# Will this change to a Trainium2 kernel pass its check?

The kernel runs 3 model parts in a row (qformer, siglip, santa) on the 8 cores of one Trainium2 chip. It is written with Tile and Bass and kept as a source tree under src/, which a build step joins into one file. The check builds it, runs it in the instruction-level simulator with the race detector on, and compares the outputs with a reference. The source before the change passes.

## The change

~~~diff
--- a/src/common/arena.py
+++ b/src/common/arena.py
@@ -2,7 +2,7 @@
 BF16, F32 = mybir.dt.bfloat16, mybir.dt.float32
 ZONES = {
     "const": 5120,
-    "vec": 23552,
+    "vec": 26624,
     "act": 21760,
     "a0": 22528,
     "a1": 22528,
--- a/src/common/matmul.py
+++ b/src/common/matmul.py
@@ -15,6 +15,13 @@
         rows = slice(base, base + in_.shape[0])
         ins = s.kit.pe.transpose(out, in_, s.kit.consts.eye[rows, rows])
     return s.mark("pe", ins)
+def columns(s, bank, pieces, out):
+    kit = s.kit
+    for col, first, row in pieces:
+        spot = kit.f32(bank)[first : first + row.shape[1], col : col + 1]
+        ins = kit.pe.matmul(spot, row, kit.consts.ones[:, 0:1], start=True, stop=True)
+    made = s.mark("pe", ins)
+    return copy(s, "dve", out[:, :], kit.f32(bank)[:, : out.shape[1]], [made])
 def add_col(s, engine, out, in_, col, after=(), scale=None):
     if engine == "act":
         return s.op("act", after, s.kit.act.activation, out, in_, ACT.Identity, bias=col)
--- a/src/common/order.py
+++ b/src/common/order.py
@@ -1,7 +1,7 @@
 from contextlib import contextmanager
 ENGINES = ("pe", "act", "dve", "pool")
-RING = 4
-VECTORS = 5
+RING = 8
+VECTORS = 4
 class Lines:
     def __init__(self, tc):
         names = [*ENGINES, *(f"load{k}" for k in range(RING)), *(f"vec{k}" for k in range(VECTORS))]
--- a/src/qformer/close.py
+++ b/src/qformer/close.py
@@ -53,7 +53,7 @@
         flipped = flips(s, [(spots[t], plan.xn[:, 3 * i + t :: K]) for t in range(3)], ready)
         for t in range(3):
             k = slice(3 * i + t, 3 * i + t + 1)
-            gain, bias = columns[:, 0, k], columns[:, 1, k]
+            gain, bias = columns[:, k], columns[:, slice(K + k.start, K + k.stop)]
             marks.append(affine_col(s, engine, out[:, 3 * i + t, :], spots[t], gain, bias, [flipped]))
     return marks
 
--- a/src/qformer/cross.py
+++ b/src/qformer/cross.py
@@ -8,8 +8,8 @@
     s.wait("pe", *normed)
     for at, cols in ((out[:, 0:128], A), (out[LOW, 128:256], B)):
         done = chain(s, at, [(plan.w_cq[:, t, cols], plan.x1T[:, t, :]) for t in range(c.TILES)])
-    a = add_col(s, "dve", plan.cq_a[:, :], out[:, 0:128], plan.b_cq[:, 0:1], [done], scale=c.SCALE)
-    return a, add_col(s, "dve", plan.cq_b[:, :], out[LOW, 128:256], plan.b_cq[LOW, 1:2], scale=c.SCALE)
+    a = add_col(s, "dve", plan.cq_a[:, :], out[:, 0:128], plan.cols_cross[:, 0:1], [done], scale=c.SCALE)
+    return a, add_col(s, "dve", plan.cq_b[:, :], out[LOW, 128:256], plan.cols_cross[LOW, 1:2], scale=c.SCALE)
 def head(plan, h):
     if h < 2:
         at = slice(h * 64, (h + 1) * 64)
--- a/src/qformer/layer.py
+++ b/src/qformer/layer.py
@@ -1,14 +1,16 @@
 from src.common.exchange import gather, scatter
 from src.common.matmul import preload, warm
 from src.common.order import section
-from src.qformer import close, cross, fold, mlp, selfattn, source
+from src.qformer import close, cross, fold, mlp, scalars, selfattn, source
 from src.siglip import config as after
 ROWS = "R p n -> S p R n"
 FIRST = (6, 1)
 def self_attention(kit, plan, wires):
     consts = kit.consts
     with section(kit, "self_attention") as s:
-        warm(s, 9, 7)
+        warm(s, 7, 7)
+        scalars.self_attention(s, plan, 6)
+        warm(s, 2, 7)
         turned = selfattn.turn(s, plan)
         scores, v_0, v_1 = selfattn.project(s, plan, turned)
         evacs = [source.turn(s, plan, 0, 2, "act")]
@@ -33,20 +35,24 @@
         s.banks([mixed[1]], 1)
         s.keep([marks[2]], plan.xs, plan.x, plan.xqT, plan.xsT, plan.w_q, plan.w_k, plan.w_v)
         s.keep([marks[2]], plan.q_a, plan.q_b, plan.k_a, plan.k_b)
-        s.keep([marks[2]], plan.v, plan.p, plan.pT, plan.b_q, plan.b_k, plan.b_v)
-        s.rest(plan.mem, plan.memT, *plan.soft.tensors, consts.eye, consts.zeros)
+        s.keep([marks[2]], plan.v, plan.p, plan.pT)
+        s.rest(plan.mem, plan.memT, plan.cols_self, *plan.soft.tensors, consts.eye, consts.zeros, consts.ones)
     wires.post("mix1", [gather(plan.all1[:, :, :], plan.mix1[:, :], ROWS)])
 def source_keys(kit, plan, wires, stream):
     with section(kit, "source_keys") as s:
         started = close.residual(s, FIRST, plan.b_o, plan.x)
+        biased = scalars.source(s, plan, 3)
         a = source.keys(s, plan, 2)
-        s.op("pool", (), kit.pool.tensor_copy, plan.norm_a[:, :, :], plan.norm_a16[:, :, :])
         gate = s.gate(a)
+        normed = scalars.first_norm(s, plan, 7)
         s.keep([a], plan.ck_a)
         s.banks([a], 2)
-        s.keep([started], plan.x, plan.b_o, kit.consts.eye, kit.consts.ones)
+        s.banks([biased], 3)
+        s.banks([normed], 7)
+        s.keep([started], plan.x, plan.b_o, kit.consts.eye)
+        s.keep([normed], kit.consts.ones)
         s.banks([started], *FIRST)
-        s.rest(plan.memT, plan.w_ck, plan.b_ck, plan.norm_a, plan.norm_a16)
+        s.rest(plan.memT, plan.w_ck, plan.cols_source)
     stream.batch("vec1", gate)
     wires.swap("keys a", source.swap(plan, "keys a"))
 def first_close(kit, plan, wires, stream):
@@ -59,8 +65,11 @@
         projected = close.project(s, plan, FIRST, plan.mixT, plan.w_o)
         gate = s.gate(projected[1])
         evac = []
-        fill = lambda: evac.append(source.third_head(s, plan, 4, paired))
-        normed = close.norm(s, plan, FIRST, (0, 3), projected, plan.x1T, plan.norm_a, fill)
+        def fill():
+            evac.append(source.third_head(s, plan, 4, paired))
+            evac.append(scalars.cross(s, plan, 7))
+        normed = close.norm(s, plan, FIRST, (0, 3), projected, plan.x1T, plan.cols_a, fill)
+        s.banks(evac[1:], 7)
         out = evac[0]()
         s.keep(out[:1], plan.ck_b)
         s.keep(out[1:], plan.v_2)
@@ -69,8 +78,8 @@
         s.banks([normed[2]], 0)
         s.banks([normed[5]], 3)
         s.banks([normed[2], normed[5]], *FIRST)
-        s.rest(plan.mixT, plan.xn, plan.w_o, plan.w_ck, plan.w_cv, plan.w_2, plan.memT, plan.b_ck)
-        s.rest(plan.norm_a, *plan.stats.tensors, kit.consts.eye, kit.consts.power)
+        s.rest(plan.mixT, plan.xn, plan.w_o, plan.w_ck, plan.w_cv, plan.w_2, plan.memT, plan.cols_source)
+        s.rest(plan.cols_a, *plan.stats.tensors, kit.consts.eye, kit.consts.power, kit.consts.ones)
     stream.batch("vec2", gate)
     wires.swap("keys b", source.swap(plan, "keys b"))
 SCORES = (4, 5, 6, 7, 0, 1)
@@ -94,12 +103,11 @@
         s.keep([asked[1]], plan.cq_a, plan.cq_b)
         s.keep(exps, plan.cp, plan.soft.sm)
         s.keep([exps[1], tops[1]], plan.soft.nb)
-        s.rest(plan.x1T, plan.w_cq, plan.b_cq, plan.ck_a, plan.v_2, plan.w_cv, plan.memT, kit.consts.eye)
+        s.rest(plan.x1T, plan.w_cq, plan.cols_cross, plan.ck_a, plan.v_2, plan.w_cv, plan.memT, kit.consts.eye)
     wires.swap("values", source.swap(plan, "values"))
     return exps
 def cross_attention(kit, plan, wires, stream):
     with section(kit, "cross_attention") as s:
-        s.op("pool", (), kit.pool.tensor_copy, plan.norm_c[:, :, :], plan.norm_c16[:, :, :])
         scored = cross.scores(s, plan, SCORES, (2,), ())
         gate = s.gate(scored[1])
         exps = [cross.exponentials(s, plan, 1, SCORES, ())]
@@ -113,7 +121,7 @@
         third = cross.turn(s, plan, 2, 4, cross.spread(s, plan, 2, exps[1]))
         turned.append(third("dve"))
         marks.append(cross.mix(s, plan, CROSS_MIX, 2, turned[2]))
-        mixed = selfattn.finish_mix(s, CROSS_MIX, marks, plan.b_cv, plan.mix2)
+        mixed = selfattn.finish_mix(s, CROSS_MIX, marks, plan.cols_cross[:, 2:4], plan.mix2)
         preload(s, kit.ACT.Gelu_apprx_tanh)
         s.keep(mixed, plan.mix2)
         s.banks([mixed[0]], 5)
@@ -124,7 +132,7 @@
         s.banks([turned[2]], 4)
         s.keep([scored[1]], plan.cq_b, plan.ck_b)
         s.keep([marks[2]], plan.cv, plan.cpT)
-        s.rest(plan.cp, plan.b_cv, plan.norm_c, plan.norm_c16)
+        s.rest(plan.cp, plan.cols_cross)
         s.rest(*plan.soft.tensors, kit.consts.eye, kit.consts.zeros, kit.consts.spill)
     stream.batch("w_up", gate)
     wires.post("mix2", [gather(plan.all2[:, :, :], plan.mix2[:, :], ROWS)])
@@ -134,6 +142,7 @@
         close.residual_turned(s, rows, plan.b_co, plan.x1T)
         pack.turn(s, 2)
         mlp.start(s, plan, sums)
+        s.wait("pe", scalars.second_norm(s, plan, 3))
         warmed = warm(s, 7, 3)
         picked = close.pick(s, plan, plan.all2)
         gate = s.gate(picked[0])
@@ -145,7 +154,7 @@
         projected = close.project(s, plan, rows, plan.mixT, plan.w_co)
         gate = s.gate(projected[1])
         s.keep(projected, plan.w_co)
-        normed = close.norm(s, plan, rows, (2, 3), projected, plan.x2T, plan.norm_c, lambda: warm(s, 10, 5))
+        normed = close.norm(s, plan, rows, (2, 3), projected, plan.x2T, plan.cols_c, lambda: warm(s, 10, 5))
         hid = [mlp.up(s, plan, pack, 0, banks[0], normed), mlp.up(s, plan, pack, 1, banks[1])]
         mlp.residual(s, plan, sums)
         for m in range(2, 6):
@@ -160,7 +169,7 @@
         s.banks([out[1]], 7)
         s.banks([hid[5]], 5, 6, 0, 1, 3)
         s.rest(plan.x2T, plan.mixT, plan.xn, plan.w_up, plan.w_down, plan.hid)
-        s.rest(pack.cols, plan.norm_c, *plan.stats.tensors, consts.eye, consts.power, consts.eye4, consts.zeros, consts.spill)
+        s.rest(pack.cols, plan.cols_c, *plan.stats.tensors, consts.eye, consts.power, consts.eye4, consts.zeros, consts.spill)
         s.banks([hid[5]], 2)
     stream.batch("w_o a of siglip", gate)
     wires.post("parts", [scatter(plan.parts[:, :], plan.part[:, :], "R (S r) n -> S (R r) n")])
--- a/src/qformer/loads.py
+++ b/src/qformer/loads.py
@@ -1,38 +1,28 @@
-from src.common.stream import by_blocks, by_rows, column, row
+from src.common.stream import by_blocks, by_rows, row
 from src.qformer import config as c
 def early_vectors(kit, plan):
     ins = kit.ins
-    heads = lambda name, low=(0, 64): head_columns(getattr(plan, name), ins["qformer_" + name], low)
-    b_o = row(plan.b_o, ins["qformer_b_o"])
-    return [*heads("b_k", (0,)), *heads("b_q", (0,))], heads("b_v"), [*heads("b_ck"), b_o, *columns(ins, plan.norm_a16, "a")]
+    rows = lambda *names: [row(getattr(plan, name), ins["qformer_" + name]) for name in names]
+    return rows("b_k", "b_q", "b_v"), rows("b_o", "b_ck", "g_a", "b_a")
 def source(kit, plan):
     ins = kit.ins
     load = lambda order, name: order(name, getattr(plan, name), ins["qformer_" + name])
-    mem = ins["qformer_mem"]
     yield "x", plan.xs, [(plan.xs[:, :, :], ins["qformer_x"].rearrange("(i p) n -> p i n", p=128))]
     yield from (load(by_blocks, name) for name in ("w_k", "w_q", "w_v"))
-    yield "mem", plan.mem, [(plan.mem[:, i, :], mem[i * 128 : (i + 1) * 128, :]) for i in range(4)]
+    yield load(by_blocks, "mem")
     yield load(by_blocks, "w_ck")
     yield "w_o", plan.w_o, mix_rows(plan.w_o, ins["qformer_w_o"])
     yield load(by_blocks, "w_cv")
     yield load(by_blocks, "w_cq")
-    cols = [part for name in ("b_cq", "b_cv") for part in head_columns(getattr(plan, name), ins["qformer_" + name])]
-    yield "vec1", None, cols
+    yield "vec1", None, [row(getattr(plan, name), ins["qformer_" + name]) for name in ("b_cq", "b_cv")]
     yield "w_co", plan.w_co, mix_rows(plan.w_co, ins["qformer_w_co"])
     yield load(by_blocks, "w_up")
     yield load(by_rows, "w_down")
 def late_vectors(kit, plan, pack):
     ins = kit.ins
     yield from pack.load_flat("b_up", ins["qformer_b_up"])
-    for name in ("b_co", "b_down", "g_m", "b_m"):
+    for name in ("b_co", "b_down", "g_m", "b_m", "g_c", "b_c"):
         yield row(getattr(plan, name), ins["qformer_" + name])
-    yield from columns(ins, plan.norm_c16, "c")
-def head_columns(tensor, src, low=(0, 64)):
-    third = [(tensor, tensor[h : h + 64, 1:2], src[128:192].unsqueeze(1)) for h in low]
-    return [(tensor, tensor[:, 0:1], src[0:128].unsqueeze(1)), *third]
-def columns(ins, tensor, name):
-    for i, kind in enumerate("gb"):
-        yield column(tensor, tensor[:, i, :], ins[f"qformer_{kind}_{name}"])
 def mix_rows(dst, src):
     grouped = src.rearrange("(g j) n -> j g n", j=c.COLS)
     pairs = src.rearrange("(j h r) n -> h r j n", h=2, r=c.COLS)
--- a/src/qformer/plan.py
+++ b/src/qformer/plan.py
@@ -91,15 +91,14 @@
         }
     def vectors(self, kit):
         row = lambda n: ([1, n], BF16)
-        items = dict.fromkeys(("b_q", "b_k", "b_v", "b_cq", "b_ck", "b_cv"), ([128, 2], BF16))
-        items |= {name: row(c.DIM) for name in ("b_o", "b_co", "b_down")}
-        items |= dict.fromkeys(("norm_a16", "norm_c16"), ([128, 2, c.TILES], BF16))
-        items |= dict.fromkeys(("norm_a", "norm_c"), ([128, 2, c.TILES], F32))
+        items = {name: row(c.COLS) for name in ("b_q", "b_k", "b_v", "b_cq", "b_ck", "b_cv")}
+        items |= {name: row(c.DIM) for name in ("b_o", "b_co", "b_down", "g_a", "b_a", "g_c", "b_c")}
+        items |= {f"cols_{name}": ([128, n], F32) for name, n in (("self", 6), ("source", 2), ("a", 12), ("cross", 4), ("c", 12))}
         items |= dict.fromkeys(("g_m", "b_m"), ([32, c.DIM], BF16))
         at = 0
         for name, tensor in kit.line_up("vec", items, at).items():
             setattr(self, name, tensor)
-        at = 6 * 32 + 3 * 2 * c.DIM + 2 * 32 + 2 * 64 + 2 * 2 * c.DIM
+        at = 6 * 384 + 7 * 2 * c.DIM + 3 * 32 + 2 * 64 + 2 * 2 * c.DIM
         self.soft = Soft(kit, "qs", "vec", at, 128, 12)
         self.stats = Stats(kit, "qn", "vec", at + Soft.size(12), 128, 3)
         self.end = at + Soft.size(12) + Stats.size(3)
--- /dev/null
+++ b/src/qformer/scalars.py
@@ -0,0 +1,31 @@
+from src.common.matmul import columns
+from src.qformer import config as c
+def heads(*rows):
+    pieces = []
+    for i, row in enumerate(rows):
+        third = row[:, 128:192]
+        pieces += [(2 * i, 0, row[:, 0:128]), (2 * i + 1, 0, third), (2 * i + 1, 64, third)]
+    return pieces
+def norm(gain, bias):
+    return [(i * c.TILES + k, 0, row[:, k :: c.TILES]) for i, row in enumerate((gain, bias)) for k in range(c.TILES)]
+def self_attention(s, plan, bank):
+    done = columns(s, bank, heads(plan.b_q, plan.b_k, plan.b_v), plan.cols_self)
+    s.keep([done], plan.b_q, plan.b_k, plan.b_v)
+    return done
+def source(s, plan, bank):
+    done = columns(s, bank, heads(plan.b_ck), plan.cols_source)
+    s.keep([done], plan.b_ck)
+    return done
+def first_norm(s, plan, bank):
+    done = columns(s, bank, norm(plan.g_a, plan.b_a), plan.cols_a)
+    s.keep([done], plan.g_a, plan.b_a, plan.cols_a)
+    return done
+def cross(s, plan, bank):
+    done = columns(s, bank, heads(plan.b_cq, plan.b_cv), plan.cols_cross)
+    s.keep([done], plan.b_cq, plan.b_cv, plan.cols_cross)
+    return done
+def second_norm(s, plan, bank):
+    done = columns(s, bank, norm(plan.g_c, plan.b_c), plan.cols_c)
+    s.keep([done], plan.g_c, plan.b_c, plan.cols_c)
+    return done
+
--- a/src/qformer/selfattn.py
+++ b/src/qformer/selfattn.py
@@ -28,10 +28,10 @@
     xq, _ = pick(s, plan, turned)
     columns(q[:, 0:128], plan.w_q, A, plan.xqT, after=[xq])
     q_done = columns(q[LOW, 128:256], plan.w_q, B, plan.xqT)
-    k_a_out = add_col(s, "act", plan.k_a[:, :], k_a, plan.b_k[:, 0:1], [k_a_done])
-    k_b_out = add_col(s, "act", plan.k_b[:, :], k_b, plan.b_k[LOW, 1:2], [k_b_done])
-    add_col(s, "dve", plan.q_a[:, :], q[:, 0:128], plan.b_q[:, 0:1], [q_done], scale=c.SCALE)
-    q_out = add_col(s, "dve", plan.q_b[:, :], q[LOW, 128:256], plan.b_q[LOW, 1:2], scale=c.SCALE)
+    k_a_out = add_col(s, "act", plan.k_a[:, :], k_a, plan.cols_self[:, 2:3], [k_a_done])
+    k_b_out = add_col(s, "act", plan.k_b[:, :], k_b, plan.cols_self[LOW, 3:4], [k_b_done])
+    add_col(s, "dve", plan.q_a[:, :], q[:, 0:128], plan.cols_self[:, 0:1], [q_done], scale=c.SCALE)
+    q_out = add_col(s, "dve", plan.q_b[:, :], q[LOW, 128:256], plan.cols_self[LOW, 1:2], scale=c.SCALE)
     v = []
     for i in range(2):
         out = kit.f32(i)[:, 0:192]
@@ -68,7 +68,7 @@
             turned[h - 1] = copy(s, *turned[h - 1])
     turned[2] = copy(s, *turned[2])
     marks = [mix_head(s, MIX, plan.v, plan.pT, 2, h, [turned[h], *v_marks]) for h in range(3)]
-    return marks, turned, finish_mix(s, MIX, marks, plan.b_v, plan.mix1)
+    return marks, turned, finish_mix(s, MIX, marks, plan.cols_self[:, 4:6], plan.mix1)
 MIX = (6, 1)
 def mix_head(s, banks, v, p_turned, tiles, h, after):
     low, high = slice(0, 64), slice(64, 128)
--- a/src/qformer/source.py
+++ b/src/qformer/source.py
@@ -14,7 +14,7 @@
 def keys(s, plan, bank):
     out = s.kit.f32(bank)
     done = chain(s, out, [(plan.w_ck[:, t, 0:128], plan.memT[:, t, :]) for t in range(K)])
-    return add_col(s, "dve", plan.ck_a[:, 0, :], out, plan.b_ck[:, 0:1], [done])
+    return add_col(s, "dve", plan.ck_a[:, 0, :], out, plan.cols_source[:, 0:1], [done])
 def pair_weights(s, plan):
     pool = s.kit.pool
     s.op("pool", (), pool.tensor_copy, plan.w_2[:, :, 0:64], plan.w_ck[:, :, 128:192])
@@ -22,7 +22,7 @@
 def third_head(s, plan, bank, paired):
     out = s.kit.f32(bank)
     done = chain(s, out, [(plan.w_2[:, t, :], plan.memT[:, t, :]) for t in range(K)], [paired])
-    k_out = lambda: add_col(s, "act", plan.ck_b[:, 0, :], out[LOW, :], plan.b_ck[LOW, 1:2], [done])
+    k_out = lambda: add_col(s, "act", plan.ck_b[:, 0, :], out[LOW, :], plan.cols_source[LOW, 1:2], [done])
     return lambda: (k_out(), copy(s, "dve", plan.v_2[HIGH, :], out[HIGH, :], [done]))
 def turn_back(s, plan, bank):
     spots = s.kit.bf16(bank)[:, 0:256].rearrange("p (m n) -> p m n", m=4)
--- a/src/schedule.py
+++ b/src/schedule.py
@@ -65,7 +65,7 @@
         zeros = kit.consts.fill(s)
         kit.read_half("dve")
         read = s.op("dve", (), kit.dve.memset, three.own32[:, ds(kit.half["dve"], 1)], 0.0)
-        for line, loads in zip(("vec0", "vec3", "vec4"), early_vectors(kit, one)):
+        for line, loads in zip(("vec0", "vec3"), early_vectors(kit, one)):
             small(s, line, "act", loads)
         built = kit.consts.build(s)
         s.keep([preload(s, kit.ACT.Exp, [zeros])], kit.consts.spill)
~~~

## Review

The diff sets RING to 8 and VECTORS to 4 in src/common/order.py. How are lines, marks, waits and keeps built there?

~~~text
$ cat -n src/common/order.py | sed -n '1,80p'
1	from contextlib import contextmanager
2	ENGINES = ("pe", "act", "dve", "pool")
3	RING = 4
4	VECTORS = 5
5	class Lines:
6	    def __init__(self, tc):
7	        names = [*ENGINES, *(f"load{k}" for k in range(RING)), *(f"vec{k}" for k in range(VECTORS))]
8	        self.semaphores = {name: tc.alloc_semaphore(name) for name in names}
9	        self.gate, self.opened = tc.alloc_semaphore("gate"), 0
10	def whole(tensor):
11	    return tensor[tuple(slice(None) for _ in tensor.shape)]
12	class Section:
13	    def __init__(self, kit, lines, done):
14	        self.kit, self.lines, self.done = kit, lines, done
15	        self.count, self.reached = {}, {}
16	        self.engines = {"pe": kit.pe, "act": kit.act, "dve": kit.dve, "pool": kit.pool, "sp": kit.sp}
17	    def mark(self, line, ins, by=1):
18	        ins.then_inc(self.lines[line], by)
19	        self.count[line] = self.count.get(line, 0) + by
20	        return line, self.count[line]
21	    def wait(self, engine, *marks):
22	        for mark in marks:
23	            line, n = mark
24	            if self.reached.get((engine, line), 0) < n:
25	                self.engines[engine].wait_ge(self.lines[line], n)
26	                self.reached[engine, line] = n
27	    def op(self, engine, after, call, *args, **kwargs):
28	        self.wait(engine, *after)
29	        return self.mark(engine, call(*args, **kwargs))
30	    def gate(self, *marks):
31	        self.wait("pool", *marks)
32	        lines = self.kit.lines
33	        self.kit.pool.nop().then_inc(lines.gate, 1)
34	        lines.opened += 1
35	        return lines.opened
36	    def keep(self, marks, *tensors):
37	        for line, n in marks:
38	            self.done.setdefault((self.lines[line], n), []).extend(whole(t) for t in tensors)
39	    def rest(self, *tensors):
40	        self.keep([*self.count.items()], *tensors)
41	    def banks(self, marks, *numbers):
42	        self.keep(marks, *(self.kit.arena.banks[k] for k in numbers))
43	@contextmanager
44	def section(kit, name):
45	    done = {}
46	    with kit.tc.tile_critical(name=name, done=done):
47	        s = Section(kit, kit.lines.semaphores, done)
48	        yield s
49	        s.rest()
~~~

The lines show each named line counted per section and gate counted across sections, keep tying tensors to a line and count, and rest to final counts of lines used. In the diff, schedule.py before the change zips three early groups onto vec0, vec3 and vec4 and issues them through small on act. How do Stream and small pick rings, lines and waits?

~~~text
$ cat -n src/common/stream.py | sed -n '1,43p'
1	from src.common.order import RING, section
2	class Stream:
3	    def __init__(self, kit, loads):
4	        self.kit, self.todo, self.turn = kit, list(loads), 0
5	    def batch(self, until, gate=None):
6	        kit = self.kit
7	        with section(kit, "stream") as s:
8	            if gate is not None:
9	                kit.sp.wait_ge(kit.lines.gate, gate)
10	            name, vectors = None, {}
11	            while name != until:
12	                name, tensor, parts = self.todo.pop(0)
13	                if name.startswith("vec"):
14	                    vectors.setdefault(name, []).extend(t for t, _, _ in parts)
15	                    for _, dst, src in parts:
16	                        s.mark(name, kit.sp.dma_start(dst, src), 16)
17	                    continue
18	                marks = []
19	                for dst, src in parts:
20	                    line = f"load{self.turn % RING}"
21	                    self.turn += 1
22	                    if s.count.get(line):
23	                        s.wait("sp", (line, s.count[line]))
24	                    marks.append(s.mark(line, kit.sp.dma_start(dst, src), 16))
25	                s.keep(marks, tensor)
26	            for line, tensors in vectors.items():
27	                s.keep([(line, s.count[line])], *unique(tensors))
28	def unique(tensors):
29	    return {id(tensor): tensor for tensor in tensors}.values()
30	def small(s, line, queue, loads):
31	    for _, dst, src in loads:
32	        mark = s.mark(line, s.engines[queue].dma_start(dst, src), 16)
33	    s.keep([mark], *unique(tensor for tensor, _, _ in loads))
34	def by_rows(name, tensor, src):
35	    return name, tensor, [(tensor[:, :, :], src.rearrange("(k p) n -> p k n", p=128))]
36	def by_blocks(name, tensor, src):
37	    return name, tensor, [(tensor[:, :, :], src.rearrange("(p k) n -> p k n", p=128))]
38	def column(tensor, dst, src):
39	    return tensor, dst, src.rearrange("(p k) -> p k", p=128)
40	def row(tensor, src, at=0):
41	    rows, n = tensor.shape[0], src.shape[0]
42	    src = src.unsqueeze(0)
43	    return tensor, tensor[:, at : at + n], src if rows == 1 else src.to_broadcast([rows, n])
~~~

stream.py rotates load lines by RING. What are the sections of layer.py as they stand before the change, with waits, keeps and banks?

~~~text
$ cat -n src/qformer/layer.py | sed -n '1,80p'
1	from src.common.exchange import gather, scatter
2	from src.common.matmul import preload, warm
3	from src.common.order import section
4	from src.qformer import close, cross, fold, mlp, selfattn, source
5	from src.siglip import config as after
6	ROWS = "R p n -> S p R n"
7	FIRST = (6, 1)
8	def self_attention(kit, plan, wires):
9	    consts = kit.consts
10	    with section(kit, "self_attention") as s:
11	        warm(s, 9, 7)
12	        turned = selfattn.turn(s, plan)
13	        scores, v_0, v_1 = selfattn.project(s, plan, turned)
14	        evacs = [source.turn(s, plan, 0, 2, "act")]
15	        exps, v_1 = selfattn.soften(s, plan, scores, v_1)
16	        def fill(h):
17	            if h == 0:
18	                evacs.append(source.turn_rest(s, plan, 0, 3, "dve"))
19	            if h == 2:
20	                evacs.append(source.turn(s, plan, 1, 7, "dve"))
21	        marks, _, mixed = selfattn.mix(s, plan, exps, (v_0, v_1), fill)
22	        out = [evac() for evac in evacs]
23	        later = [
24	            source.turn(s, plan, 2, 4, "act"),
25	            source.turn(s, plan, 3, 0, "dve"),
26	            source.turn_rest(s, plan, 2, 5, "act"),
27	        ]
28	        out += [evac() for evac in later]
29	        for mark, bank in zip(out, (2, 3, 7, 4, 0, 5)):
30	            s.banks([mark], bank)
31	        s.keep(mixed, plan.mix1)
32	        s.banks([mixed[0]], 6)
33	        s.banks([mixed[1]], 1)
34	        s.keep([marks[2]], plan.xs, plan.x, plan.xqT, plan.xsT, plan.w_q, plan.w_k, plan.w_v)
35	        s.keep([marks[2]], plan.q_a, plan.q_b, plan.k_a, plan.k_b)
36	        s.keep([marks[2]], plan.v, plan.p, plan.pT, plan.b_q, plan.b_k, plan.b_v)
37	        s.rest(plan.mem, plan.memT, *plan.soft.tensors, consts.eye, consts.zeros)
38	    wires.post("mix1", [gather(plan.all1[:, :, :], plan.mix1[:, :], ROWS)])
39	def source_keys(kit, plan, wires, stream):
40	    with section(kit, "source_keys") as s:
41	        started = close.residual(s, FIRST, plan.b_o, plan.x)
42	        a = source.keys(s, plan, 2)
43	        s.op("pool", (), kit.pool.tensor_copy, plan.norm_a[:, :, :], plan.norm_a16[:, :, :])
44	        gate = s.gate(a)
45	        s.keep([a], plan.ck_a)
46	        s.banks([a], 2)
47	        s.keep([started], plan.x, plan.b_o, kit.consts.eye, kit.consts.ones)
48	        s.banks([started], *FIRST)
49	        s.rest(plan.memT, plan.w_ck, plan.b_ck, plan.norm_a, plan.norm_a16)
50	    stream.batch("vec1", gate)
51	    wires.swap("keys a", source.swap(plan, "keys a"))
52	def first_close(kit, plan, wires, stream):
53	    with section(kit, "first_pick") as s:
54	        picked = close.pick(s, plan, plan.all1)
55	        s.keep(picked, plan.mixT)
56	        s.rest(plan.all1)
57	    with section(kit, "first_close") as s:
58	        paired = source.pair_weights(s, plan)
59	        projected = close.project(s, plan, FIRST, plan.mixT, plan.w_o)
60	        gate = s.gate(projected[1])
61	        evac = []
62	        fill = lambda: evac.append(source.third_head(s, plan, 4, paired))
63	        normed = close.norm(s, plan, FIRST, (0, 3), projected, plan.x1T, plan.norm_a, fill)
64	        out = evac[0]()
65	        s.keep(out[:1], plan.ck_b)
66	        s.keep(out[1:], plan.v_2)
67	        s.banks(out, 4)
68	        s.keep([normed[2], normed[5]], plan.x1T)
69	        s.banks([normed[2]], 0)
70	        s.banks([normed[5]], 3)
71	        s.banks([normed[2], normed[5]], *FIRST)
72	        s.rest(plan.mixT, plan.xn, plan.w_o, plan.w_ck, plan.w_cv, plan.w_2, plan.memT, plan.b_ck)
73	        s.rest(plan.norm_a, *plan.stats.tensors, kit.consts.eye, kit.consts.power)
74	    stream.batch("vec2", gate)
75	    wires.swap("keys b", source.swap(plan, "keys b"))
76	SCORES = (4, 5, 6, 7, 0, 1)
77	CROSS_MIX = (5, 6)
78	def cross_start(kit, plan, wires):
79	    with section(kit, "cross_start") as s:
80	        asked = cross.queries(s, plan, 2, ())
~~~

layer.py shows which banks its sections free, and in the diff cols tiles take over from the norm tiles and from the b_q, b_k, b_v, b_cq, b_ck and b_cv columns as operands. Open hazards are line reuse and act reads of cols_self. Which pages in docs/ describe tile_critical and its done argument?

~~~text
$ grep -rnE 'tile_critical|done=|[Ss]emaphore.*(limit|256|race)|KiB per partition|outstanding|start=True|same engine|in order' docs
(library or docs, not printed)
~~~

The grep pointed to docs/trainium-docs/programming-models/02-tile.md lines 118 to 180 for sections. What does done= order, how do counts begin, and what does a same-engine pair get?

~~~text
$ cat -n docs/trainium-docs/programming-models/02-tile.md | sed -n '116,182p'
(library or docs, not printed)
~~~

02-tile.md lines 147 and 157 say that the values of a semaphore listed in done= start at section entry and that its increments are held back for the count of the section before; line 174 excepts increments from other cores. By line 118 the instructions of one body get no waits against each other from Tile; by line 153 a body with done= does get waits for earlier work on its tensors. What are the waits of act, pe and dve in selfattn.py around turn and project, with their banks?

~~~text
$ cat -n src/qformer/selfattn.py | sed -n '1,80p'
1	from concourse.bass import ds
2	from src.common.matmul import add_col, chain, copy, flips
3	from src.common.softmax import expo, inverse, peak, share
4	from src.qformer import config as c
5	K = c.TILES
6	A, B = slice(0, 128), slice(128, 192)
7	LOW = slice(0, 64)
8	def turn(s, plan):
9	    marks = []
10	    for bank in (0, 1):
11	        tiles = s.kit.bf16(bank)[:, : 3 * 256]
12	        spots = tiles.rearrange("p (k i n) -> p k i n", k=3, i=2)
13	        flipped = flips(s, [(spots[:, k, i, :], plan.xs[:, i, 3 * bank + k :: K]) for k in range(3) for i in range(2)])
14	        out = plan.xsT[:, 3 * bank : 3 * bank + 3, :].rearrange("p k n -> p (k n)")
15	        marks.append(copy(s, "dve", out, tiles, [flipped]))
16	    return marks
17	def pick(s, plan, turned):
18	    half = s.kit.half["dve"]
19	    xq = copy(s, "dve", plan.xqT[:, :, :], plan.xsT[:, :, ds(half * c.HALF, c.HALF)], turned)
20	    return xq, copy(s, "dve", plan.x[:, :], plan.xs[:, ds(half, 1), :].squeeze(1))
21	def project(s, plan, turned):
22	    kit = s.kit
23	    q, k_a, k_b = kit.f32(2), kit.f32(3)[:, 0:256], kit.f32(4)[LOW, 0:256]
24	    def columns(out, w, cols, x, **more):
25	        return chain(s, out, [(w[:, t, cols], x[:, t, :]) for t in range(K)], **more)
26	    k_a_done = columns(k_a, plan.w_k, A, plan.xsT, each=[turned[0]] * 3 + [turned[1]] * 3)
27	    k_b_done = columns(k_b, plan.w_k, B, plan.xsT)
28	    xq, _ = pick(s, plan, turned)
29	    columns(q[:, 0:128], plan.w_q, A, plan.xqT, after=[xq])
30	    q_done = columns(q[LOW, 128:256], plan.w_q, B, plan.xqT)
31	    k_a_out = add_col(s, "act", plan.k_a[:, :], k_a, plan.b_k[:, 0:1], [k_a_done])
32	    k_b_out = add_col(s, "act", plan.k_b[:, :], k_b, plan.b_k[LOW, 1:2], [k_b_done])
33	    add_col(s, "dve", plan.q_a[:, :], q[:, 0:128], plan.b_q[:, 0:1], [q_done], scale=c.SCALE)
34	    q_out = add_col(s, "dve", plan.q_b[:, :], q[LOW, 128:256], plan.b_q[LOW, 1:2], scale=c.SCALE)
35	    v = []
36	    for i in range(2):
37	        out = kit.f32(i)[:, 0:192]
38	        done = chain(s, out, [(plan.xsT[:, t, i * 128 : (i + 1) * 128], plan.w_v[:, t, :]) for t in range(K)])
39	        v.append((out, done))
40	        if i == 0:
41	            scores = score(s, plan, q_out, k_a_out, k_b_out)
42	    v_0 = copy(s, "dve", plan.v[:, 0, :], v[0][0], [v[0][1]])
43	    return scores, v_0, v[1]
44	def score(s, plan, q, k_a, k_b):
45	    out = [s.kit.f32(bank)[:, 0:256] for bank in (5, 6, 7)]
46	    parts = (slice(0, 64), slice(64, 128))
47	    marks = [chain(s, out[h], [(plan.q_a[at, :], plan.k_a[at, :])], [q, k_a]) for h, at in enumerate(parts)]
48	    marks.append(chain(s, out[2], [(plan.q_b[:, :], plan.k_b[:, :])], [k_b]))
49	    return [*zip(out, marks)]
50	def soften(s, plan, scores, v_1):
51	    soft, p = plan.soft, plan.p
52	    tops = [peak(s, soft, slice(h, h + 1), scores[h][0], [scores[h][1]]) for h in range(3)]
53	    exps = [expo(s, soft, h, p[:, h, :], scores[h][0], [tops[h]]) for h in range(3)]
54	    v_out = copy(s, "act", plan.v[:, 1, :], v_1[0], [v_1[1]])
55	    return exps, v_out
56	def mix(s, plan, exps, v_marks, fill):
57	    kit, soft, p = s.kit, plan.soft, plan.p
58	    banks, engines, turned = (4, 0, 5), ("dve", "dve", "act"), []
59	    for h in range(3):
60	        done = inverse(s, soft, slice(h, h + 1), [exps[h]])
61	        shared = share(s, "dve", soft, h, p[:, h, :], [done])
62	        tiles = kit.bf16(banks[h])[:, 0:256]
63	        moves = [(tiles[:, kt * 128 : (kt + 1) * 128], p[:, h, kt * 128 : (kt + 1) * 128]) for kt in range(2)]
64	        flipped = flips(s, moves, [shared])
65	        fill(h)
66	        turned.append((engines[h], plan.pT[:, 2 * h : 2 * h + 2, :].rearrange("p k n -> p (k n)"), tiles, [flipped]))
67	        if h:
68	            turned[h - 1] = copy(s, *turned[h - 1])
69	    turned[2] = copy(s, *turned[2])
70	    marks = [mix_head(s, MIX, plan.v, plan.pT, 2, h, [turned[h], *v_marks]) for h in range(3)]
71	    return marks, turned, finish_mix(s, MIX, marks, plan.b_v, plan.mix1)
72	MIX = (6, 1)
73	def mix_head(s, banks, v, p_turned, tiles, h, after):
74	    low, high = slice(0, 64), slice(64, 128)
75	    first, second = s.kit.f32(banks[0]), s.kit.f32(banks[1])
76	    whole = [(first[(low, high)[h], 0:128], slice(0, 128))] if h < 2 else [(second[low, 0:64], low), (second[high, 0:64], high)]
77	    s.wait("pe", *after)
78	    for spot, positions in whole:
79	        done = chain(s, spot, [(v[:, t, h * 64 : (h + 1) * 64], p_turned[:, tiles * h + t, positions]) for t in range(tiles)])
80	    return done
~~~

selfattn.py lines 26 to 41 chain act and pe behind turned dve marks. The project function passes k_a_done to act. What are the waits of chain, copy, warm, add_col, flips and affine_col in src/common/matmul.py?

~~~text
$ cat -n src/common/matmul.py | sed -n '1,42p'
1	from concourse import mybir
2	ALU = mybir.AluOpType
3	ACT = mybir.ActivationFunctionType
4	def chain(s, out, pairs, after=(), start=True, stop=True, each=None):
5	    s.wait("pe", *after)
6	    last = len(pairs) - 1
7	    for i, (lhs_t, rhs) in enumerate(pairs):
8	        if each:
9	            s.wait("pe", each[i])
10	        ins = s.kit.pe.matmul(out, lhs_t, rhs, start=start and i == 0, stop=stop and i == last)
11	    return s.mark("pe", ins)
12	def flips(s, moves, after=(), base=0):
13	    s.wait("pe", *after)
14	    for out, in_ in moves:
15	        rows = slice(base, base + in_.shape[0])
16	        ins = s.kit.pe.transpose(out, in_, s.kit.consts.eye[rows, rows])
17	    return s.mark("pe", ins)
18	def add_col(s, engine, out, in_, col, after=(), scale=None):
19	    if engine == "act":
20	        return s.op("act", after, s.kit.act.activation, out, in_, ACT.Identity, bias=col)
21	    call = s.engines[engine].tensor_scalar
22	    if scale is None:
23	        return s.op(engine, after, call, out, in_, col, None, ALU.add)
24	    return s.op(engine, after, call, out, in_, col, scale, ALU.add, ALU.mult)
25	def preload(s, func, after=()):
26	    spill = s.kit.consts.spill[:, :]
27	    return s.op("act", after, s.kit.act.activation, spill, s.kit.consts.zeros[:, 0:1], func)
28	def warm(s, n, bank):
29	    kit = s.kit
30	    for _ in range(n):
31	        ins = kit.pe.matmul(kit.f32(bank), kit.consts.zeros[:, :128], kit.consts.zeros[:, :], start=True, stop=True)
32	    return s.mark("pe", ins)
33	def affine_col(s, engine, out, in_, gain, bias, after=()):
34	    if engine == "act":
35	        return s.op("act", after, s.kit.act.activation, out, in_, ACT.Identity, bias=bias, scale=gain)
36	    return s.op(engine, after, s.engines[engine].tensor_scalar, out, in_, gain, bias, ALU.mult, ALU.add)
37	def copy(s, engine, out, in_, after=(), scale=None):
38	    if scale is not None and engine != "act":
39	        return s.op(engine, after, s.engines[engine].tensor_scalar, out, in_, scale, None, ALU.mult)
40	    if engine == "act":
41	        return s.op("act", after, s.kit.act.activation, out, in_, ACT.Copy, scale=1.0 if scale is None else scale)
42	    return s.op(engine, after, s.engines[engine].tensor_copy, out, in_)
~~~

The read of matmul.py showed add_col passing the column as bias or scalar with no wait of its own. pick passes dve marks back to dve, while source_keys passes none to keys for cols_source. By 02-tile.md line 118 Tile leaves the instructions of a body without waits against each other, also on a single engine. The earlier docs grep pointed to docs/trainium-docs/engines/02-vector-engine.md lines 333 to 355 for overlap of vector instructions. What do the docs say of one engine reading its own write?

~~~text
$ grep -rnE '[Rr]ace detector|race_detector|RaceCondition|read-after-write|RAW\b|own (earlier )?(write|result)|same[- ]engine (RAW|hazard|depend)' docs/trainium-docs
(library or docs, not printed)
~~~

The docs grep pointed to docs/trainium-docs/engines/02-vector-engine.md line 325 on a scalar read right after its write on DVE. What does that page say of that pair?

~~~text
$ cat -n docs/trainium-docs/engines/02-vector-engine.md | sed -n '319,331p'
(library or docs, not printed)
~~~

In src/qformer/source.py, does keys wait on anything besides its own PE chain before reading the bias column on DVE?

~~~text
$ cat -n src/qformer/source.py | sed -n '1,42p'
1	from src.common.matmul import add_col, chain, copy, flips
2	from src.qformer import config as c
3	K = c.SOURCE_TILES
4	LOW, HIGH = slice(0, 64), slice(64, 128)
5	def turn(s, plan, m, bank, engine, after=()):
6	    spots = s.kit.bf16(bank).rearrange("p (k n) -> p k n", k=8)
7	    flipped = flips(s, [(spots[:, k, :], plan.mem[:, m, k::K]) for k in range(8)], after)
8	    return lambda: copy(s, engine, plan.memT[:, 0:8, m * 128 : (m + 1) * 128], spots, [flipped])
9	def turn_rest(s, plan, m, bank, engine, after=()):
10	    spots = s.kit.bf16(bank)[:, : 6 * 128].rearrange("p (k n) -> p k n", k=3)
11	    moves = [(spots[:, k, i * 128 : (i + 1) * 128], plan.mem[:, m + i, 8 + k :: K]) for i in range(2) for k in range(3)]
12	    flipped = flips(s, moves, after)
13	    return lambda: copy(s, engine, plan.memT[:, 8:11, m * 128 : (m + 2) * 128], spots, [flipped])
14	def keys(s, plan, bank):
15	    out = s.kit.f32(bank)
16	    done = chain(s, out, [(plan.w_ck[:, t, 0:128], plan.memT[:, t, :]) for t in range(K)])
17	    return add_col(s, "dve", plan.ck_a[:, 0, :], out, plan.b_ck[:, 0:1], [done])
18	def pair_weights(s, plan):
19	    pool = s.kit.pool
20	    s.op("pool", (), pool.tensor_copy, plan.w_2[:, :, 0:64], plan.w_ck[:, :, 128:192])
21	    return s.op("pool", (), pool.tensor_copy, plan.w_2[:, :, 64:128], plan.w_cv[:, :, 128:192])
22	def third_head(s, plan, bank, paired):
23	    out = s.kit.f32(bank)
24	    done = chain(s, out, [(plan.w_2[:, t, :], plan.memT[:, t, :]) for t in range(K)], [paired])
25	    k_out = lambda: add_col(s, "act", plan.ck_b[:, 0, :], out[LOW, :], plan.b_ck[LOW, 1:2], [done])
26	    return lambda: (k_out(), copy(s, "dve", plan.v_2[HIGH, :], out[HIGH, :], [done]))
27	def turn_back(s, plan, bank):
28	    spots = s.kit.bf16(bank)[:, 0:256].rearrange("p (m n) -> p m n", m=4)
29	    flipped = flips(s, [(spots[:, m, :], plan.v_2[HIGH, m * 128 : (m + 1) * 128]) for m in range(4)], base=64)
30	    return copy(s, "act", plan.cv[:, 0:4, 128:192], spots, [flipped])
31	def values(s, plan, m, bank, engine):
32	    out = s.kit.f32(bank)
33	    for i in range(2):
34	        at = slice((m + i) * 128, (m + i + 1) * 128)
35	        done = chain(s, out[:, i * 128 : (i + 1) * 128], [(plan.memT[:, t, at], plan.w_cv[:, t, 0:128]) for t in range(K)])
36	    spots = out[:, 0:256].rearrange("p (i n) -> p i n", i=2)
37	    return lambda: copy(s, engine, plan.cv[:, m : m + 2, 0:128], spots, [done])
38	def swap(plan, name):
39	    if name == "values":
40	        return [(plan.cv[:, 4:8, :], plan.cv[:, 0:4, :])]
41	    keys = plan.ck_a if name == "keys a" else plan.ck_b
42	    return [(keys[:, 1, :], keys[:, 0, :])]
~~~

source.py lines 14 to 17 show that keys passes add_col no mark besides that of its PE chain, and 02-vector-engine.md line 325 reports stale reads, measured on trn2 in the default relaxed ordering mode, for pairs of consecutive DVE instructions without a semaphore, one of them a fresh tensor_reduce result read as a per-partition scalar. The question for the run: does the detector report the cols_source pair?

## Verdict

1. The change loads biases as rows, transposes them by one-row PE matmuls and copies PSUM to cols_ tiles on DVE inside the sections.
2. RING and vec lines: stream.py 22 and 23 wait before a load line is used again in one batch, while vec loads share their line without a wait; across sections Tile holds back this core's increments of a listed semaphore for the earlier count (02-tile.md 157 and 174). The two early groups fit vec0 and vec3. No fault was found.
3. self_attention: k_a_done waits for turned DVE marks issued after the columns copy, and q_done for xq (selfattn.py 26 to 30), so cols_self is ordered. cols_a, cols_cross and cols_c cross sections under done keys.
4. source_keys: DVE copies bank 3 into cols_source, then keys has DVE read cols_source[:, 0:1]. Formerly a DMA, ordered by Tile, wrote b_ck. Now keys waits for its PE chain, which waits for no DVE mark in the printed lines (source.py 14 to 17, matmul.py 4 to 11), and biased is not passed. Tile adds no wait between two instructions of the same body (02-tile.md 118), and 02-vector-engine.md 325 reports stale reads for a similar pair of consecutive DVE instructions without a semaphore, measured on trn2 in the default relaxed ordering mode. This weighs most: likely a data race.

Forecast: data race.

## The check

~~~text
tile_stack_qformer_siglip_santa.py: 40 modules, 1817 lines
E   concourse.bass_interp.WorkerRaceCondition: Worker process crashed during simulation: 1 (exit code 1), 2 (exit code 1), 3 (exit code 1), 4 (exit code 1), 5 (exit code 1), 6 (exit code 1), 7 (exit code 1), 8 (exit code 1)
E   Worker 1 raised bass_rust.RaceCondition: Single-core race (core 0)
E   READ(timed_kernel/cols_source_167) without proper synchronization with prior op WRITE(timed_kernel/cols_source_167) which is DVE instruction #33, but this READ is only synchronized with DVE instructions through #32.
E   Prior Instruction I-554 : DVE TensorCopy wait:S[dve]>=32 out=[dt.float32@timed_kernel/cols_source_167_set:[[2, 128], [1, 2]]] in=[dt.float32@bank3_set:[[512, 128], [1, 2]]]  update:S[dve]++1 layer=timed_kernel
E   Current Instruction I-567 : DVE TensorScalarPtr wait:S[DMAHOSTGEN0_88]>=16 out=[dt.bfloat16@timed_kernel/ck_a_130_set:[[1024, 128], [1, 512]]] in=[dt.float32@bank2_set:[[512, 128], [1, 512]], dt.float32@timed_kernel/cols_source_167_set:[[2, 128], [1, 1]]] op0=AluOpType.add reverse0=False op1=AluOpType.bypass reverse1=False apply_transpose=False is_tensor_scalar_addr=False is_scalar_tensor_tensor=False is_tensor_tensor_scan=False negate_second_output=False  update:S[dve]++1 layer=timed_kernel
E   Prior WRITE AP: PhysicalAccessPattern(ap=[[2, 128], [1, 2]], offset=0, dtype=dt.float32, dynamic_ap_info=None, memref='timed_kernel/cols_source_167', memsetref='timed_kernel/cols_source_167_set', shape_register=None, bass_ap=None)
E   Current READ AP: PhysicalAccessPattern(ap=[[2, 128], [1, 1]], offset=0, dtype=dt.float32, dynamic_ap_info=None, memref='timed_kernel/cols_source_167', memsetref='timed_kernel/cols_source_167_set', shape_register=None, bass_ap=None)
E   Shadow view of prior WRITE:321
E   Shadow view of current READ:371
E   Prior Instruction Traceback:
E     File "test_sim_stack_qformer_siglip_santa.py", line 1161, in test_tile_stack_qformer_siglip_santa
E       _rtest()
E     File "test_sim_stack_qformer_siglip_santa.py", line 867, in test_tile_stack_qformer_siglip_santa
E       _ret = tile_stack_qformer_siglip_santa_kernel(tc, ins, outs)
E     File "src/main.py:6, in tile_stack_qformer_siglip_santa_kernel
E       schedule__run(tc, ins, outs)
E     File "src/schedule.py:38, in schedule__run
E       qformer_layer__source_keys(kit, one, wires, stream)
E     File "src/qformer/layer.py:44, in qformer_layer__source_keys
E       biased = qformer_scalars__source(s, plan, 3)
E     File "src/qformer/scalars.py:16, in qformer_scalars__source
E       done = common_matmul__columns(s, bank, qformer_scalars__heads(plan.b_ck), plan.cols_source)
E     File "src/common/matmul.py:24, in common_matmul__columns
E       return common_matmul__copy(s, "dve", out[:, :], kit.f32(bank)[:, : out.shape[1]], [made])
E     File "src/common/matmul.py:49, in common_matmul__copy
E       return s.op(engine, after, s.engines[engine].tensor_copy, out, in_)
E     File "src/common/order.py:29, in op
E       return self.mark(engine, call(*args, **kwargs))
E   Current Instruction Traceback:
E     File "test_sim_stack_qformer_siglip_santa.py", line 1161, in test_tile_stack_qformer_siglip_santa
E       _rtest()
E     File "test_sim_stack_qformer_siglip_santa.py", line 867, in test_tile_stack_qformer_siglip_santa
E       _ret = tile_stack_qformer_siglip_santa_kernel(tc, ins, outs)
E     File "src/main.py:6, in tile_stack_qformer_siglip_santa_kernel
E       schedule__run(tc, ins, outs)
E     File "src/schedule.py:38, in schedule__run
E       qformer_layer__source_keys(kit, one, wires, stream)
E     File "src/qformer/layer.py:45, in qformer_layer__source_keys
E       a = qformer_source__keys(s, plan, 2)
E     File "src/qformer/source.py:17, in qformer_source__keys
...
E     File "src/common/order.py:29, in op
E       return self.mark(engine, call(*args, **kwargs))
E   caused by RuntimeError: in instruction I-567: OpDebugInfo(OpDebugInfoData { op_name: None, tensorizer_id: None, filename: Some("tile_stack_qformer_siglip_santa.py"), lineno: Some(203), bass_funcname: Some("common_order__Section.op"), kernel_name: Some("test_tile_stack_qformer_siglip_santa:timed_kernel"), 
E   (The other workers' errors are in this exception's `raised`, and on stderr.)
1 failed
~~~

## Finding the cause

The run answered yes: the detector names the write of cols_source as DVE instruction 33 and a read synchronized through 32. Which lines of the changed src/ call keys, take biased and read cols_source?

~~~text
$ grep -rnE 'source\.keys|def keys|biased|cols_source' src
src/qformer/layer.py:44:        biased = scalars.source(s, plan, 3)
src/qformer/layer.py:45:        a = source.keys(s, plan, 2)
src/qformer/layer.py:50:        s.banks([biased], 3)
src/qformer/layer.py:55:        s.rest(plan.memT, plan.w_ck, plan.cols_source)
src/qformer/layer.py:81:        s.rest(plan.mixT, plan.xn, plan.w_o, plan.w_ck, plan.w_cv, plan.w_2, plan.memT, plan.cols_source)
src/qformer/source.py:14:def keys(s, plan, bank):
src/qformer/source.py:17:    return add_col(s, "dve", plan.ck_a[:, 0, :], out, plan.cols_source[:, 0:1], [done])
src/qformer/source.py:25:    k_out = lambda: add_col(s, "act", plan.ck_b[:, 0, :], out[LOW, :], plan.cols_source[LOW, 1:2], [done])
src/qformer/scalars.py:16:    done = columns(s, bank, heads(plan.b_ck), plan.cols_source)
~~~

The grep showed that layer.py line 45 is the call of keys, source.py line 14 its definition, and that biased goes to banks on line 50 but not to keys. The question for the run: does the pair in source_keys pass once the mark is waited for?

The message names cols_source: its write by the TensorCopy I-554, DVE instruction 33, and its read by TensorScalarPtr I-567, synchronized with DVE through 32. The copy comes from columns (matmul.py line 24), called on scalars.py line 16 in scalars.source, which layer.py line 44 calls; the read is add_col in keys (source.py line 17), called on layer.py line 45. keys waits for done, the mark of its PE chain, and that chain carries no wait for the copy. Inside a section Tile adds no wait between two instructions of one engine, so DVE may read the bias column before the copy has landed. The change set it off by replacing the DMA-loaded b_ck with cols_source, made on DVE in the same section, without handing the mark biased to keys.

~~~diff
--- a/src/qformer/layer.py
+++ b/src/qformer/layer.py
@@ -42,7 +42,7 @@
     with section(kit, "source_keys") as s:
         started = close.residual(s, FIRST, plan.b_o, plan.x)
         biased = scalars.source(s, plan, 3)
-        a = source.keys(s, plan, 2)
+        a = source.keys(s, plan, 2, biased)
         gate = s.gate(a)
         normed = scalars.first_norm(s, plan, 7)
         s.keep([a], plan.ck_a)
--- a/src/qformer/source.py
+++ b/src/qformer/source.py
@@ -11,10 +11,10 @@
     moves = [(spots[:, k, i * 128 : (i + 1) * 128], plan.mem[:, m + i, 8 + k :: K]) for i in range(2) for k in range(3)]
     flipped = flips(s, moves, after)
     return lambda: copy(s, engine, plan.memT[:, 8:11, m * 128 : (m + 2) * 128], spots, [flipped])
-def keys(s, plan, bank):
+def keys(s, plan, bank, biased):
     out = s.kit.f32(bank)
     done = chain(s, out, [(plan.w_ck[:, t, 0:128], plan.memT[:, t, :]) for t in range(K)])
-    return add_col(s, "dve", plan.ck_a[:, 0, :], out, plan.cols_source[:, 0:1], [done])
+    return add_col(s, "dve", plan.ck_a[:, 0, :], out, plan.cols_source[:, 0:1], [done, biased])
 def pair_weights(s, plan):
     pool = s.kit.pool
     s.op("pool", (), pool.tensor_copy, plan.w_2[:, :, 0:64], plan.w_ck[:, :, 128:192])
~~~

DVE waits for its own copy mark before the add in keys, so the race on cols_source should go. The check likely passes; the other new columns are read across sections or behind later DVE marks.

~~~text
tile_stack_qformer_siglip_santa.py: 40 modules, 1817 lines
Relative error of output 0 in the simulator: 4.841e-03
Relative error of output 1 in the simulator: 5.892e-03
Relative error of output 2 in the simulator: 6.663e-03
1 passed
~~~

The fix was run again with one part left out at a time (lines of the changed kernel):
- src/qformer/layer.py:45: needed; without it: E   TypeError: qformer_source__keys() missing 1 required positional argument: 'biased'
- src/qformer/source.py:14: needed; without it: E   TypeError: qformer_source__keys() takes 3 positional arguments but 4 were given
- src/qformer/source.py:17: needed; without it: E   concourse.bass_interp.WorkerRaceCondition: Worker process crashed during simulation: 1 (exit code 1), 2 (exit code 1), 3 (exit code 1), 4 (exit code 1), 5 (exit code 1), 6 (exit code 1), 7 (exit c

## Why

In src/qformer/layer.py, source_keys has DVE copy bank 3 into cols_source, and keys in src/qformer/source.py then has DVE read that tile as its bias column. Tile adds no waits between the instructions of one tile_critical body, even on a single engine (02-tile.md); keys waited for its PE chain, and that chain waited for no mark of the copy. The changed kernel stopped with a RaceCondition: the write was DVE instruction 33, the read synchronized through 32. With biased handed to keys and added to the waits of add_col the check passed; without the edit of source.py line 17 a WorkerRaceCondition came back.

In these runs, the DVE read in keys of a tile written by DVE in the same section failed while no wait covered the write, and held once DVE waited for its mark, as pick does for xsT.

Read before the verdict: src/common/order.py:1-80, src/common/stream.py:1-43, src/qformer/layer.py:1-80, docs/trainium-docs/programming-models/02-tile.md:116-182, src/qformer/selfattn.py:1-80, src/common/matmul.py:1-42, docs/trainium-docs/engines/02-vector-engine.md:319-331, src/qformer/source.py:1-42.
